# Will this change to a Trainium2 kernel pass its check?

The kernel runs 3 model parts in a row (loftr, citri, dsdec) on the 8 cores of one Trainium2 chip. It is written with Tile and Bass and kept as a source tree under src/, which a build step joins into one file. The check builds it, runs it in the instruction-level simulator with the race detector on, and compares the outputs with a reference. The source before the change passes.

## The change

~~~diff
--- a/src/citri/conv.py
+++ b/src/citri/conv.py
@@ -2,8 +2,8 @@
 from src.common.ops import OP, spread
 from src.common.gemm import product
 BANKS = (0, 1, 7)
-def diagonals(k, n, blocks):
-    k.nc.gpsimd.wait_ge(k.act, n.act)
+def diagonals(k, n, act, blocks):
+    k.nc.gpsimd.wait_ge(k.act, act)
     for b in blocks:
         taps = k.a.vc2[:, 0:88].rearrange("p (j b) -> p j b", b=8)[:, :, b]
         k.nc.gpsimd.affine_select(out=k.a.diag[:, b], in_=spread(taps, 2, 128), compare_op=OP.is_equal, fill=0.0, base=0,
--- a/src/citri/load.py
+++ b/src/citri/load.py
@@ -11,8 +11,7 @@
     consts.rows(k.nc.sync, k.small.citri, k.a.vr2b, [k.ins["citri_" + v] for v in ("g_a0", "b_a0", "b_up0", "b_down0", "b_sq0", "b_ex0", "ls0")])
 def taps(k, n):
     k.nc.tensor.wait_ge(k.small.taps, 16)
-    k.nc.tensor.wait_ge(k.dve, n.dve)
-    return consts.turn(k, n, k.a.vr2, 88, 7, k.a.vc2[:, 0:88])
+    return consts.turn(k, n, k.a.vr2, 88, 0, k.a.vc2[:, 0:88])
 def columns(k, n, bank):
     k.nc.tensor.wait_ge(k.small.citri, 112)
     n = consts.turn(k, n, k.a.vr2b, 49, bank, k.a.vc2[:, 88:137])
--- a/src/common/kernel.py
+++ b/src/common/kernel.py
@@ -5,7 +5,7 @@
 Counts = namedtuple("Counts", "pe act dve pool")
 START = Counts(0, 0, 0, 0)
 RING = 8
-SMALL = "gains taps citri dsdec edge x0 x1 loftr keys values latent bdown"
+SMALL = "gains taps citri dsdec edge x0 x1 loftr keys values queries latent bdown"
 SECTIONS = "state dense pair gate attend project mlp final"
 MARKS = "begun keep0 keep1 norm3 state gate kvs qs mixs os hid3 pair y0 y0r y1r h3 parts rows1 y1 out0 out1 out2 out3"
 ROWS = "y0 y1 fs"
--- a/src/loftr/load.py
+++ b/src/loftr/load.py
@@ -1,7 +1,7 @@
 import concourse.bass as bass
 from src.citri import load as citri
 from src.common import consts, stream
-from src.loftr.plan import WQ
+from src.loftr.plan import WO
 def weights(k, *names):
     tiles = dict(w_k=k.a.wk, w_v=k.a.wv, w_q=k.a.wq, w_o=k.a.wo, w_mup=k.a.wmup, w_mdown=k.a.wmdown)
     return [(tiles[name][:], k.ins["loftr_" + name].rearrange("(b p) c -> p b c", p=128), ()) for name in names]
@@ -18,7 +18,7 @@
     consts.edges(k, sp, pid)
     consts.rows(sp, k.small.loftr, a.vr1b, [ins["loftr_" + v] for v in ("g_m", "b_m", "b_mup", "b_mdown")])
     sp.wait_ge(k.small.values, 32)
-    stream.run(k, WQ, weights(k, "w_q"))
+    stream.run(k, WO, weights(k, "w_o"))
     consts.rows(act, k.small.gains, a.vr1, [ins["loftr_g_a"], ins["loftr_b_a"]])
     act.preload_act_table_set("natural_log_exp_and_others")
     act.wait_ge(k.dve, 2)
@@ -28,7 +28,10 @@
     bias(act, k.small.loftr, 2, "b_q")
     bias(act, k.small.loftr, 3, "b_o")
     citri.vectors(k)
+def queries(k):
+    ((out, src, _),) = weights(k, "w_q")
+    k.nc.scalar.dma_start(out=out, in_=src).then_inc(k.small.queries, 16)
 def columns(k, n):
     k.nc.tensor.wait_ge(k.small.loftr, 96)
-    return consts.turn(k, n, k.a.vr1b, 20, 3, k.a.vc1[:, 8:28])
+    return consts.turn(k, n, k.a.vr1b, 20, 7, k.a.vc1[:, 8:28])
 
--- a/src/loftr/oproj.py
+++ b/src/loftr/oproj.py
@@ -13,11 +13,11 @@
         ins = add(k, b, a.brow[:, 3, c], a.e0[:])
     ins.then_inc(k.pe, 1)
     return n._replace(pe=n.pe + 1)
-def run(k, n):
+def run(k, n, dve):
     nc, a = k.nc, k.a
     stream.wait(nc.tensor, k, WO)
     for h in range(2):
-        nc.tensor.wait_ge(k.dve, n.dve - 1 + h)
+        nc.tensor.wait_ge(k.dve, dve - 1 + h)
         for b in range(4):
             for i in (2 * h, 2 * h + 1):
                 ins = add(k, b, a.wo[:, i, b * 128:b * 128 + 128], a.mixT[:, i, :], stop=i == 3)
--- a/src/loftr/plan.py
+++ b/src/loftr/plan.py
@@ -1,8 +1,8 @@
-WQ, WO, WMUP, WMDOWN = 0, 1, 3, 8
+WO, WMUP, WMDOWN = 1, 3, 8
 STATE = (
-    "ident ones5 ones10 ones11 e0 eps edge x vr1 vr1b brow vc1 xh st1 mv1 rs1 hT neg ek kk vv qT sn sd wk wv wq vr2 vr2b "
+    "ident ones5 ones10 ones11 e0 eps edge x vr1 brow vc1 xh st1 mv1 rs1 hT neg ek kk vv qT sn sd wk wv wq wo vr2 vr2b vr1b "
 )
 DENSE = (
-    "ident eps edge vr2 vr2b gl lat0 lat1 lat2 lat3 latT0 latT1 latT2 wuk wq3 sall sn sd qT neg mixT brow wo x1b ones5 mu1 c1 c1q rs2 h2 gb1 vc1 wmup hid1 wmdown y0c y0o "
+    "ident eps e0 x edge vr1b vr2 vr2b gl lat0 lat1 lat2 lat3 latT0 latT1 latT2 wuk wq3 sall sn sd qT neg mixT brow wo x1b ones5 mu1 c1 c1q rs2 h2 gb1 vc1 wmup hid1 wmdown y0c y0o "
 )
 
--- a/src/loftr/query.py
+++ b/src/loftr/query.py
@@ -1,12 +1,10 @@
-from src.common import stream
 from src.common.ops import AF, OP
 from src.loftr.config import NP, SMALL
-from src.loftr.plan import WQ
 from src.common.gemm import block, product
 QUERIES = (4, 7)
 def project(k, n):
     nc, a = k.nc, k.a
-    stream.wait(nc.tensor, k, WQ)
+    nc.tensor.wait_ge(k.small.queries, 16)
     nc.tensor.wait_ge(k.small.loftr, 96)
     for h in range(2):
         for b in (2 * h, 2 * h + 1):
--- a/src/schedule.py
+++ b/src/schedule.py
@@ -28,6 +28,7 @@
         n = r = norm.rows(k, n, 0, s.act)
         consts.warm(k, 3, 24)
         n, ready = norm.blocks(k, n, 0, r.pe, g.act)
+        load.queries(k)
         n = s = norm.stats(k, n, 1)
         n = p = kv.first(k, n, 0, ready)
         n = u = norm.rows(k, n, 1, s.act)
@@ -49,8 +50,6 @@
         kv.state(k, f, 0, k.mark.state)
         n = kv.state(k, n, 1, k.mark.state)
         n = query.project(k, n)
-        n = load.columns(k, n)
-        n = oproj.begin(k, n)
         n = consts.means(k, n)
         close(k, n, "state")
     return n
@@ -63,16 +62,18 @@
 def second(k, n):
     a = k.a
     with section(k, "dense", "4567", plan1.DENSE + plan2.DENSE, ("begun", 1, "h3 y0r"), ("norm3", 1, "wup", "0123")):
-        k.nc.sync.wait_ge(k.dve, n.dve)
-        n = mlp.bias(k, n)
-        wo, up, rest = load.weights(k, "w_o", "w_mup", "w_mdown")
-        stream.run(k, plan1.WO, [wo, load3.cache(k, 0), *stream.pieces(up), load3.cache(k, 1), *stream.pieces(rest)])
-        n = load2.taps(k, n)
-        n = conv.diagonals(k, n, range(8))
-        n = down.begin(k, n)
+        k.nc.sync.wait_ge(k.dve, n.dve - 3)
+        up, rest = load.weights(k, "w_mup", "w_mdown")
+        stream.run(k, plan3.LAT[0], [load3.cache(k, 0), *stream.pieces(up), load3.cache(k, 1), *stream.pieces(rest)])
         n = state.total(k, n)
         n = query.mix(k, n)
-        n = o = oproj.run(k, n)
+        m = n
+        n = oproj.begin(k, n)
+        n = load.columns(k, load2.taps(k, n))
+        n = conv.diagonals(k, n, n.act - 1, range(8))
+        n = down.begin(k, n)
+        n = o = oproj.run(k, n, m.dve)
+        n = mlp.bias(k, n)
         late = []
         def more(n):
             late.extend((n.pe, ((0, 7, n.act - 1, 0),)))
~~~

## Review

The diff moves the w_q load out of the stream to a plain scalar-queue transfer and reorders the section named dense in src/schedule.py. This read, taken from the hunks in that file, asks in what order the sections state and dense call their steps.

~~~text
$ cat -n src/schedule.py | sed -n '1,80p'
1	from src.citri import conv, down, gate, pair, up
2	from src.citri import load as load2
3	from src.citri import norm as norm2
4	from src.citri import out as out2
5	from src.citri import plan as plan2
6	from src.common import consts, rows, stream
7	from src.common.kernel import START
8	from src.common.sections import close, section, solo
9	from src.dsdec import cache, context, final, latent, scores, vectors, weights
10	from src.dsdec import down as down3
11	from src.dsdec import load as load3
12	from src.dsdec import mlp as mlp3
13	from src.dsdec import oproj as oproj3
14	from src.dsdec import plan as plan3
15	from src.dsdec import query as query3
16	from src.loftr import kv, load, mlp, norm, oproj, out, query, state
17	from src.loftr import plan as plan1
18	def first(k):
19	    with section(k, "state", "01234567", plan1.STATE, ("state", 4, "ssend")):
20	        load.start(k)
21	        n = consts.fixed(k, START)
22	        n = kv.counts(k, state.blank(k, n))
23	        k.nc.tensor.wait_ge(k.dve, 1)
24	        consts.warm(k, 3, 38)
25	        n = g = norm.gains(k, n)
26	        consts.warm(k, 3, 8)
27	        n = s = norm.stats(k, n, 0)
28	        n = r = norm.rows(k, n, 0, s.act)
29	        consts.warm(k, 3, 24)
30	        n, ready = norm.blocks(k, n, 0, r.pe, g.act)
31	        n = s = norm.stats(k, n, 1)
32	        n = p = kv.first(k, n, 0, ready)
33	        n = u = norm.rows(k, n, 1, s.act)
34	        n = m = kv.low(k, n, 0, p.pe)
35	        n, ready = norm.blocks(k, n, 1, u.pe, g.act)
36	        n = e = kv.power(k, n, 0, m.dve)
37	        k.nc.tensor.wait_ge(k.pool, 3)
38	        n = p = kv.second(k, n, 0, ready)
39	        n = m = kv.low(k, n, 1, p.pe)
40	        n = kv.keys(k, n, 0, e.act)
41	        n = p = kv.first(k, n, 1)
42	        n = e = kv.power(k, n, 1, m.dve)
43	        n = kv.values(k, n, 0, p.pe)
44	        n = p = kv.second(k, n, 1)
45	        f = n
46	        n = kv.keys(k, n, 1, e.act)
47	        n = kv.values(k, n, 1, p.pe)
48	        consts.warm(k, 5, 4)
49	        kv.state(k, f, 0, k.mark.state)
50	        n = kv.state(k, n, 1, k.mark.state)
51	        n = query.project(k, n)
52	        n = load.columns(k, n)
53	        n = oproj.begin(k, n)
54	        n = consts.means(k, n)
55	        close(k, n, "state")
56	    return n
57	def between(k, b, bank):
58	    before = []
59	    def wait(n):
60	        before.append(n.pe)
61	        return cache.turned(k, n, b, (bank,))
62	    return wait, lambda n: cache.copied(k, n, b, (bank,), before[0], alone=True)
63	def second(k, n):
64	    a = k.a
65	    with section(k, "dense", "4567", plan1.DENSE + plan2.DENSE, ("begun", 1, "h3 y0r"), ("norm3", 1, "wup", "0123")):
66	        k.nc.sync.wait_ge(k.dve, n.dve)
67	        n = mlp.bias(k, n)
68	        wo, up, rest = load.weights(k, "w_o", "w_mup", "w_mdown")
69	        stream.run(k, plan1.WO, [wo, load3.cache(k, 0), *stream.pieces(up), load3.cache(k, 1), *stream.pieces(rest)])
70	        n = load2.taps(k, n)
71	        n = conv.diagonals(k, n, range(8))
72	        n = down.begin(k, n)
73	        n = state.total(k, n)
74	        n = query.mix(k, n)
75	        n = o = oproj.run(k, n)
76	        late = []
77	        def more(n):
78	            late.extend((n.pe, ((0, 7, n.act - 1, 0),)))
79	            return cache.turned(k, n, 1, late[1])
80	        n = mlp.norm(k, n, *between(k, 0, (3, 4, 0, 0)), more)
~~~

Lines 51-54 and 66-75 show the old order: columns and begin stood near the end of section state, and one stream.run from plan1.WO stood near the start of dense. The change streams w_o alone and then the rest from plan3.LAT[0]. This grep, from the stream.run calls of the diff, asks where stream numbers are defined, issued and awaited.

~~~text
$ grep -rnE 'stream\.|k\.stream|\bWQ\b|\bWO\b|LAT\b|WMUP|WMDOWN|def (run|wait|pieces)\b' src
src/citri/down.py:26:            stream.wait(nc.tensor, k, WDOWN)
src/citri/norm.py:4:def run(k, n, pe, fill):
src/citri/gate.py:20:    stream.wait(nc.tensor, k, WSQ)
src/citri/gate.py:39:    stream.wait(nc.tensor, k, WEX)
src/citri/conv.py:25:def run(k, n, ready):
src/citri/up.py:7:def run(k, n, own, dve=0, free=(), between=None):
src/citri/up.py:16:        ready = [[(k.dve, dve - 7 + i), stream.landed(k, WUP + b // 4)] if own and o == 0 else [] for i, b in enumerate(ORDER)]
src/schedule.py:59:    def wait(n):
src/schedule.py:69:        stream.run(k, plan1.WO, [wo, load3.cache(k, 0), *stream.pieces(up), load3.cache(k, 1), *stream.pieces(rest)])
src/schedule.py:86:        stream.run(k, plan2.WUP, [*load2.up(k), *(load3.cache(k, b) for b in range(2, 4))])
src/schedule.py:87:        stream.run(k, plan2.WDOWN, load2.second(k, o.pe))
src/schedule.py:88:        stream.run(k, plan3.WUK, [load3.keys(k), *load3.queries(k)])
src/schedule.py:125:        n = vectors.gains(k, n, k.a.wq3, 0, 384, *(stream.landed(k, plan3.WQ + i) for i in range(stream.PIECES)))
src/schedule.py:127:        stream.behind(k, 1)
src/schedule.py:128:        stream.run(k, plan2.WEX, [load2.excite(k)])
src/schedule.py:143:        stream.behind(k, 2)
src/schedule.py:144:        stream.run(k, plan3.LAT[4], load3.third(k))
src/schedule.py:164:        stream.behind(k, 3)
src/schedule.py:165:        stream.run(k, plan3.WUV + 1, load3.fourth(k))
src/schedule.py:199:def run(k):
src/schedule.py:205:    stream.release(k)
src/schedule.py:212:    stream.release(k)
src/schedule.py:219:    stream.release(k)
src/schedule.py:235:    stream.release(k)
src/schedule.py:237:        stream.behind(k, 4)
src/schedule.py:238:        stream.run(k, plan3.WDOWN, load3.sixth(k))
src/common/stream.py:2:def run(k, first, loads):
src/common/stream.py:11:def pieces(load):
src/common/stream.py:17:def wait(engine, k, i, count=1):
src/loftr/query.py:4:from src.loftr.plan import WQ
src/loftr/query.py:9:    stream.wait(nc.tensor, k, WQ)
src/loftr/mlp.py:4:from src.loftr.plan import WMDOWN, WMUP
src/loftr/mlp.py:31:    stream.wait(nc.tensor, k, WMUP, stream.PIECES)
src/loftr/mlp.py:45:    stream.wait(nc.tensor, k, WMDOWN, stream.PIECES)
src/loftr/plan.py:1:WQ, WO, WMUP, WMDOWN = 0, 1, 3, 8
src/loftr/load.py:4:from src.loftr.plan import WQ
src/loftr/load.py:21:    stream.run(k, WQ, weights(k, "w_q"))
src/loftr/oproj.py:3:from src.loftr.plan import WO
src/loftr/oproj.py:16:def run(k, n):
src/loftr/oproj.py:18:    stream.wait(nc.tensor, k, WO)
(54 lines in all)
~~~

The grep placed run, pieces and wait of the stream in src/common/stream.py and the old numbers WQ, WO, WMUP, WMDOWN as 0, 1, 3, 8; 14 of 54 lines were cut off. This read of that file asks how run numbers its loads, and what wait counts.

~~~text
$ cat -n src/common/stream.py | sed -n '1,50p'
1	from src.common.kernel import RING
2	def run(k, first, loads):
3	    sp = k.nc.sync
4	    for i, (out, src, credits) in enumerate(loads, first):
5	        if i >= RING:
6	            sp.wait_ge(k.ring[i % RING], 16 * (i // RING))
7	        for sem, value in credits:
8	            sp.wait_ge(sem, value)
9	        sp.dma_start(out=out, in_=src).then_inc(k.ring[i % RING], 16)
10	PIECES = 4
11	def pieces(load):
12	    out, src, credits = load
13	    m = out.shape[1] // PIECES
14	    return [(out[:, i * m:i * m + m], src[:, i * m:i * m + m], () if i else credits) for i in range(PIECES)]
15	def landed(k, i):
16	    return k.ring[i % RING], 16 * (i // RING + 1)
17	def wait(engine, k, i, count=1):
18	    for j in range(count):
19	        engine.wait_ge(*landed(k, i + j))
20	def release(k):
21	    k.tc.no_sync_barrier()
22	    k.nc.gpsimd.nop().then_inc(k.go, 1)
23	    k.tc.no_sync_barrier()
24	def behind(k, i):
25	    k.nc.sync.wait_ge(k.go, i)
~~~

Lines 4-9 number loads from first: load i increments ring[i % RING] by 16, and from 8 on the sync engine first waits for the earlier load of that slot. The change leaves load 0 unissued. From that, this grep asks who else increments, waits on or clears a ring semaphore.

~~~text
$ grep -rnE '\bring\b|RING|landed|stream\.wait|sem_clear|stream\.run' src
src/citri/down.py:26:            stream.wait(nc.tensor, k, WDOWN)
src/citri/gate.py:20:    stream.wait(nc.tensor, k, WSQ)
src/citri/gate.py:39:    stream.wait(nc.tensor, k, WEX)
src/citri/up.py:16:        ready = [[(k.dve, dve - 7 + i), stream.landed(k, WUP + b // 4)] if own and o == 0 else [] for i, b in enumerate(ORDER)]
src/schedule.py:69:        stream.run(k, plan1.WO, [wo, load3.cache(k, 0), *stream.pieces(up), load3.cache(k, 1), *stream.pieces(rest)])
src/schedule.py:86:        stream.run(k, plan2.WUP, [*load2.up(k), *(load3.cache(k, b) for b in range(2, 4))])
src/schedule.py:87:        stream.run(k, plan2.WDOWN, load2.second(k, o.pe))
src/schedule.py:88:        stream.run(k, plan3.WUK, [load3.keys(k), *load3.queries(k)])
src/schedule.py:125:        n = vectors.gains(k, n, k.a.wq3, 0, 384, *(stream.landed(k, plan3.WQ + i) for i in range(stream.PIECES)))
src/schedule.py:128:        stream.run(k, plan2.WEX, [load2.excite(k)])
src/schedule.py:144:        stream.run(k, plan3.LAT[4], load3.third(k))
src/schedule.py:165:        stream.run(k, plan3.WUV + 1, load3.fourth(k))
src/schedule.py:215:        rows.landed(k, out.every(k), k.far.y0, 3, (k.own.y0, 48), k.mark.y0)
src/schedule.py:238:        stream.run(k, plan3.WDOWN, load3.sixth(k))
src/schedule.py:245:        rows.landed(k, [k.y1[:, :]], k.far.y1, 2, (k.own.y1, 32), k.mark.y1)
src/common/stream.py:1:from src.common.kernel import RING
src/common/stream.py:5:        if i >= RING:
src/common/stream.py:6:            sp.wait_ge(k.ring[i % RING], 16 * (i // RING))
src/common/stream.py:9:        sp.dma_start(out=out, in_=src).then_inc(k.ring[i % RING], 16)
src/common/stream.py:15:def landed(k, i):
src/common/stream.py:16:    return k.ring[i % RING], 16 * (i // RING + 1)
src/common/stream.py:19:        engine.wait_ge(*landed(k, i + j))
src/common/rows.py:21:def landed(k, every, far, count, own, mark):
src/common/kernel.py:7:RING = 8
src/common/kernel.py:19:        self.ring = [tc.alloc_semaphore(f"ring{i}") for i in range(RING)]
src/loftr/query.py:9:    stream.wait(nc.tensor, k, WQ)
src/loftr/mlp.py:31:    stream.wait(nc.tensor, k, WMUP, stream.PIECES)
src/loftr/mlp.py:45:    stream.wait(nc.tensor, k, WMDOWN, stream.PIECES)
src/loftr/load.py:21:    stream.run(k, WQ, weights(k, "w_q"))
src/loftr/oproj.py:18:    stream.wait(nc.tensor, k, WO)
src/dsdec/down.py:7:        stream.wait(nc.tensor, k, WDOWN + o)
src/dsdec/query.py:10:    stream.wait(nc.tensor, k, WQ, stream.PIECES)
src/dsdec/mlp.py:28:        stream.wait(nc.tensor, k, load, stream.PIECES)
src/dsdec/cache.py:5:    stream.wait(k.nc.tensor, k, WUK)
src/dsdec/cache.py:17:                stream.wait(k.nc.tensor, k, LAT[first + i])
src/dsdec/cache.py:35:    stream.wait(nc.tensor, k, ROT)
src/dsdec/context.py:29:        stream.wait(nc.tensor, k, WUV + b)
src/dsdec/oproj.py:8:    stream.wait(nc.tensor, k, WO)
~~~

The new call in second starts at plan3.LAT[0], a name whose value no printed line shows, since the first grep was cut off. This grep, from that hunk of the diff, asks what number LAT[0] is and who waits by it.

~~~text
$ grep -rnE '\bLAT\b|WUK\b' src/dsdec
src/dsdec/plan.py:1:LAT, WUK, WQ, ROT, WUV, WO, WGATE, WUP, WDOWN = (2, 7, 14, 15, 24, 25), 18, 19, 26, 27, 31, 32, 36, 40
src/dsdec/cache.py:2:from src.dsdec.plan import LAT, ROT, WUK
src/dsdec/cache.py:5:    stream.wait(k.nc.tensor, k, WUK)
src/dsdec/cache.py:17:                stream.wait(k.nc.tensor, k, LAT[first + i])
~~~

The complete list shows ring increments at src/common/stream.py line 9, no clear, and LAT[0] is 2, so load 8 waits for ring[0]. Other outcomes could come sooner. From k.small and SMALL in the diff, this read asks how src/common/kernel.py allocates semaphores and tiles.

~~~text
$ cat -n src/common/kernel.py | sed -n '1,60p'
1	from collections import namedtuple
2	from types import SimpleNamespace
3	from src.common.arena import Arena
4	from src.common.ops import BF
5	Counts = namedtuple("Counts", "pe act dve pool")
6	START = Counts(0, 0, 0, 0)
7	RING = 8
8	SMALL = "gains taps citri dsdec edge x0 x1 loftr keys values latent bdown"
9	SECTIONS = "state dense pair gate attend project mlp final"
10	MARKS = "begun keep0 keep1 norm3 state gate kvs qs mixs os hid3 pair y0 y0r y1r h3 parts rows1 y1 out0 out1 out2 out3"
11	ROWS = "y0 y1 fs"
12	class Kernel:
13	    def __init__(self, tc, ins, outs):
14	        def sems(kind, names, **options):
15	            return SimpleNamespace(**{n: tc.alloc_semaphore(f"{kind}_{n}", **options) for n in names.split()})
16	        self.tc, self.nc, self.ins, self.outs = tc, tc.nc, ins, outs
17	        self.a = Arena(tc.nc)
18	        self.pe, self.act, self.dve, self.pool = (tc.alloc_semaphore(f"at_{n}") for n in Counts._fields)
19	        self.ring = [tc.alloc_semaphore(f"ring{i}") for i in range(RING)]
20	        self.go = tc.alloc_semaphore("go")
21	        self.small, self.fin, self.mark = sems("small", SMALL), sems("fin", SECTIONS), sems("mark", MARKS)
22	        self.far, self.sent, self.own = sems("far", ROWS, fresh=True), sems("sent", ROWS + " pair"), sems("own", "y0 y1")
23	        self.pair = sems("pair", "credit h3 parts", fresh=True)
24	        self.y1 = tc.nc.dram_tensor("y1_every", [1024, 1024], BF)
~~~

The list of LAT numbers opened with 2, which makes load 8 the seventh of the new run. From the section call in the hunk of src/schedule.py, this read of the module imported at line 8 asks how plan names become memory.

~~~text
$ cat -n src/common/sections.py | sed -n '1,70p'
1	CLOSERS = 4
2	def section(k, name, banks, names, *ready):
3	    done = {(getattr(k.fin, name), CLOSERS): k.a.pick(names, banks)} | {(getattr(k.mark, m), value): k.a.pick(*what) for m, value, *what in ready}
4	    return k.tc.tile_critical(name=name, done=done)
5	def solo(k, mark, *tensors):
6	    return k.tc.tile_critical(name=mark, done={(getattr(k.mark, mark), 1): list(tensors)})
7	def close(k, n, name):
8	    for engine, sem, count in ((k.nc.tensor, k.pe, n.pe), (k.nc.scalar, k.act, n.act), (k.nc.vector, k.dve, n.dve), (k.nc.gpsimd, k.pool, n.pool)):
9	        engine.wait_ge(sem, count)
10	        engine.nop().then_inc(getattr(k.fin, name), 1)
~~~

Lines 13-24 allocate each semaphore once, and sections lines 2-4 hold the named tiles with no address given. Arena, imported at src/common/kernel.py line 3, must place them. This grep asks in which lists vr1b, x, e0 and their possible neighbours are placed.

~~~text
$ grep -rnE . src/common/arena.py
1:from src.common.ops import BF, F32
2:BASE, END = 16640, 229344
3:BANKS = 8
4:def lay(base, *items):
5:    out = {}
6:    for name, shape, dtype in items:
7:        size = 4 if dtype == F32 else 2
8:        for n in shape[1:]:
9:            size *= n
10:        out[name] = (base, shape, dtype)
11:        base += -(-size // 32) * 32
12:    return out, base
13:CONST = [
14:    ("ident", [128, 128], BF), ("ones5", [128, 128], BF), ("ones10", [128, 128], BF), ("ones11", [128, 128], BF),
15:    ("e0", [128, 184], BF), ("edge", [128, 4], F32), ("eps", [128, 4], F32), ("brow", [128, 4, 512], BF),
16:    ("vr1", [8, 128], BF), ("vr1b", [20, 128], BF), ("vc1", [128, 28], F32), ("vr2", [88, 128], BF), ("vr2b", [57, 128], BF), ("vc2", [128, 145], F32),
17:    ("vr3", [36, 128], BF), ("vc3", [128, 36], F32), ("turn", [64, 64], BF),
18:    ("whose", [96, 2, 6], BF), ("cs", [64, 2], F32), ("csb", [64, 2], BF),
19:]
20:ACT1 = [
21:    ("x", [128, 2, 512], BF), ("xh", [128, 2, 512], BF), ("st1", [128, 2, 6], F32), ("mv1", [128, 2, 2], F32), ("rs1", [128, 2], F32),
22:    ("hT", [128, 4, 192], BF), ("neg", [128, 2, 512], F32), ("ek", [128, 2, 512], BF), ("kk", [128, 2, 512], BF), ("vv", [128, 2, 4, 129], BF),
23:    ("ssend", [128, 4, 65], BF), ("sall", [128, 8, 260], BF), ("sn", [128, 4, 128], BF), ("sd", [128, 4, 128], BF),
24:    ("qT", [128, 4, 184], BF), ("mixT", [128, 4, 184], BF), ("x1b", [128, 4, 184], BF), ("c1", [128, 4, 184], BF), ("c1q", [128, 4, 184], BF),
25:    ("mu1", [128, 184], F32), ("rs2", [128, 184], F32), ("h2", [128, 4, 185], BF), ("gb1", [128, 8], F32), ("hid1", [128, 8, 184], BF),
26:]
27:KEEP = [("y0c", [128, 4, 184], BF), ("y0o", [128, 4, 128], BF), ("y0r", [128, 2, 512], BF)]
28:ACT2 = [
29:    ("ub", [128, 8, 128], BF), ("c2", [128, 8, 128], BF), ("c2q", [128, 8, 128], BF), ("mu2", [128, 128], F32), ("rs3", [128, 128], F32),
30:    ("h3", [128, 8, 129], BF), ("gb2", [128, 8], F32), ("h3p", [128, 8, 129], BF),
31:    ("hid2", [128, 8, 2, 132], BF), ("pat", [128, 14], BF), ("precv", [128, 8, 128], BF), ("yT", [128, 8, 128], BF), ("ysb", [128, 8], BF),
32:    ("e2s", [128, 121], BF), ("e2r", [128, 8, 121], BF), ("sq", [128, 4], F32), ("sqb", [128, 1], BF), ("gl", [128, 3, 8], F32),
33:    ("y1T", [128, 8, 128], BF), ("y1r", [128, 1024], BF),
34:]
35:ACT3 = [
36:    ("x3f", [128, 8, 48], F32), ("x3", [128, 8, 48], BF), ("x3q", [128, 8, 48], BF), ("r3", [128, 48], F32), ("r3c", [48, 1], F32),
37:    ("qn", [128, 2, 48], BF), ("qr", [64, 2, 48], BF), ("qs", [128, 8, 10, 6], BF), ("qall", [128, 8, 10, 6], BF), ("qpad", [128, 5, 6, 32], BF),
38:    ("kvs", [48, 72], BF), ("kvall", [6, 8, 72], BF), ("latn", [6, 512], BF), ("lsq", [128, 24], BF), ("newg", [128, 4, 6], F32), ("lrs", [128, 6], F32), ("krt", [64, 6], BF),
39:    ("newT", [128, 5, 6], BF), ("P", [96, 2, 512], BF), ("smx", [96, 2, 6], F32), ("sown", [96, 2, 3], F32), ("snew", [96, 2], F32), ("dg", [96, 2, 96], BF), ("PT", [128, 2, 4, 96], BF), ("pn", [96, 2, 6], BF), ("PTn", [6, 2, 96], BF), ("ctxT", [128, 4, 96], BF),
40:    ("y2T", [128, 16, 48], BF), *((f"y2r{q}", [48, 512], BF) for q in range(4)), ("rotT", [64, 6, 512], BF),
(106 lines in all)
~~~

Placement goes through the arena module. From the tiles named in the plan hunk of the diff, this grep asks on which lines of src/ the tiles wo, wq, vr1b and e0 are declared.

~~~text
$ grep -rnE '\b(wo|wq|vr1b|e0|xh)\b *[=:(,]|"(wo|wq|vr1b|e0|wmdown|xh)"|^ *\(?"?(wo|vr1b) ' src
src/schedule.py:68:        wo, up, rest = load.weights(k, "w_o", "w_mup", "w_mdown")
src/schedule.py:69:        stream.run(k, plan1.WO, [wo, load3.cache(k, 0), *stream.pieces(up), load3.cache(k, 1), *stream.pieces(rest)])
src/common/arena.py:15:    ("e0", [128, 184], BF), ("edge", [128, 4], F32), ("eps", [128, 4], F32), ("brow", [128, 4, 512], BF),
src/common/arena.py:16:    ("vr1", [8, 128], BF), ("vr1b", [20, 128], BF), ("vc1", [128, 28], F32), ("vr2", [88, 128], BF), ("vr2b", [57, 128], BF), ("vc2", [128, 145], F32),
src/common/arena.py:21:    ("x", [128, 2, 512], BF), ("xh", [128, 2, 512], BF), ("st1", [128, 2, 6], F32), ("mv1", [128, 2, 2], F32), ("rs1", [128, 2], F32),
src/common/arena.py:48:W1 = [("wk", [128, 4, 512], BF), ("wv", [128, 4, 512], BF), ("wq", [128, 4, 512], BF), ("wo", [128, 4, 512], BF)]
src/common/arena.py:51:W2 = [("wmup", [128, 4, 1024], BF), ("wmdown", [128, 8, 512], BF)]
src/loftr/query.py:14:            ins = product(k, out, [(block(a.brow, 2, b), a.e0[:])] + [(block(a.wq, i, b), a.hT[:, i, 0:NP]) for i in range(4)])
src/loftr/load.py:6:    tiles = dict(w_k=k.a.wk, w_v=k.a.wv, w_q=k.a.wq, w_o=k.a.wo, w_mup=k.a.wmup, w_mdown=k.a.wmdown)
src/loftr/load.py:19:    consts.rows(sp, k.small.loftr, a.vr1b, [ins["loftr_" + v] for v in ("g_m", "b_m", "b_mup", "b_mdown")])
src/loftr/load.py:33:    return consts.turn(k, n, k.a.vr1b, 20, 3, k.a.vc1[:, 8:28])
~~~

The last grep showed shapes: wk, wv, wq and wo form list W1 at line 48, wmup and wmdown list W2 at line 51, but not where either list starts. This read of the rest of src/common/arena.py asks where both lists start, and so where wo and wmup lie.

~~~text
$ cat -n src/common/arena.py | sed -n '41,106p'
41	]
42	PSEND = [("psend", [128, 8, 128], BF)]
43	ACT3B = [
44	    ("mixs", [128, 16, 6], BF), ("mixall", [128, 8, 96], BF), ("os", [128, 2, 48], BF), ("oall", [128, 8, 96], BF),
45	    ("xn", [128, 16, 48], F32), ("xnq", [128, 16, 48], BF), ("xg2", [128, 16, 48], BF), ("r4", [128, 48], F32),
46	    ("gt", [128, 3, 48], F32), ("tt", [128, 3, 48], F32), ("ut", [128, 3, 48], F32), ("hid3", [128, 3, 48], BF), ("fs", [128, 96], BF),
47	]
48	W1 = [("wk", [128, 4, 512], BF), ("wv", [128, 4, 512], BF), ("wq", [128, 4, 512], BF), ("wo", [128, 4, 512], BF)]
49	W1B = [("wdown", [128, 8, 1024], BF)]
50	W1C = [("wupg", [128, 16, 384], BF)]
51	W2 = [("wmup", [128, 4, 1024], BF), ("wmdown", [128, 8, 512], BF)]
52	W2B = [("wgate", [128, 16, 384], BF), ("hidall", [128, 8, 144], BF), ("fall", [128, 8, 96], BF)]
53	W3 = [("wup", [128, 8, 1024], BF)]
54	W3B = [(f"wuv{b}", [128, 2048], BF) for b in range(4)]
55	W4 = [(f"latT{b}", [128, 4, 512], BF) for b in range(3)]
56	DIAG = [("diag", [128, 8, 11, 128], BF)]
57	DIAGB = [*((f"latT{b}", [128, 4, 512], BF) for b in range(3, 6)), ("wo3", [128, 16, 256], BF)]
58	LATE = [("wdown3", [128, 24, 256], BF)]
59	OWN = [("wq3", [128, 16, 384], BF), ("wsq", [128, 8, 128], BF), ("wex", [128, 1024], BF), *((f"lat{b}", [128, 4, 512], BF) for b in range(6)),
60	       ("rot", [128, 6, 4, 64], BF),
61	       ("wkv", [128, 16, 72], BF), ("wuk", [128, 4, 2, 128], BF), ("wukT", [128, 2, 512], BF)]
62	ROWS0 = [("yb", [128, 8, 512], BF), ("yc", [128, 2, 512], BF), ("ya", [128, 512], BF)]
63	def plan():
64	    spots, marks = {}, {}
65	    def put(mark, base, items, room=None):
66	        got, end = lay(base, *items)
67	        assert room is None or end <= base + room, (mark, end - base, room)
68	        spots.update(got)
69	        marks[mark] = end
70	        return end
71	    a = put("const", BASE, CONST)
72	    b = max(put("act1", a, ACT1), put("act3", a, ACT3))
73	    c = put("keep", b, KEEP)
74	    d = put("act2", c, ACT2)
75	    put("psend", spots["c2"][0], PSEND, 2048)
76	    put("act3b", c, ACT3B, 12832)
77	    e = put("w1", d, W1)
78	    put("w1b", d, W1B, e - d)
79	    put("w1c", d, W1C, e - d)
80	    f = put("w2", e, W2)
81	    put("w2b", e, W2B, f - e)
82	    h = put("w3", f, W3)
83	    put("w3b", f, W3B, h - f)
84	    f = put("w4", h, W4)
85	    g = put("diag", f, DIAG)
86	    put("diagb", f, DIAGB, g - f)
87	    put("own", g, OWN)
88	    put("late", g, LATE, 12288)
89	    put("rows0", spots["lat4"][0], ROWS0, 2 * 4096 + 3072)
90	    return spots, marks
91	class Arena:
92	    def __init__(self, nc):
93	        spots, marks = plan()
94	        0 and print({k: v - BASE for k, v in marks.items()}, "room", END - BASE)
95	        self.slab = nc.alloc_sbuf_tensor("slab", [128, (END - BASE) // 2 - 64], BF)
96	        for name, (offset, shape, dtype) in spots.items():
97	            setattr(self, name, nc.alloc_sbuf_tensor_at(name, shape, dtype, offset=offset))
98	        self.lat, self.latT, self.wuv = ([getattr(self, f"{name}{b}") for b in range(count)] for name, count in (("lat", 6), ("latT", 6), ("wuv", 4)))
99	        self.y2r = [getattr(self, f"y2r{q}") for q in range(4)]
100	        self.bank = [nc.alloc_psum_tensor(f"bank{i}", [128, 512], F32) for i in range(BANKS)]
101	    def pick(self, names, banks=""):
102	        return [getattr(self, n)[:] for n in names.split()] + [self.bank[int(b)][:] for b in banks]
103	    def f32(self, i):
104	        return self.bank[i][:]
105	    def bf(self, i):
106	        return self.bank[i][:].bitcast(BF)
~~~

The diff puts w_o on the stream at line 21 of src/loftr/load.py and adds a scalar transfer for w_q. This read of that file asks which wait stands ahead of line 21.

~~~text
$ cat -n src/loftr/load.py | sed -n '1,34p'
1	import concourse.bass as bass
2	from src.citri import load as citri
3	from src.common import consts, stream
4	from src.loftr.plan import WQ
5	def weights(k, *names):
6	    tiles = dict(w_k=k.a.wk, w_v=k.a.wv, w_q=k.a.wq, w_o=k.a.wo, w_mup=k.a.wmup, w_mdown=k.a.wmdown)
7	    return [(tiles[name][:], k.ins["loftr_" + name].rearrange("(b p) c -> p b c", p=128), ()) for name in names]
8	def start(k):
9	    a, ins, sp, act = k.a, k.ins, k.nc.sync, k.nc.scalar
10	    x, pid = ins["loftr_x"], sp.partition_id()
11	    def bias(engine, sem, i, name):
12	        engine.dma_start(out=a.brow[0:1, i, :], in_=ins["loftr_" + name].rearrange("(o c) -> o c", o=1)).then_inc(sem, 16)
13	    for at, tile, first, n in ((pid * 116 + 90, 0, 0, 128), ((pid * 12 + 90) % 96, 1, 0, 6), (pid * 12, 1, 6, 18), (pid * 32 + 1024, 1, 24, 32)):
14	        sp.dma_start(out=a.x[first:first + n, tile, :], in_=x[bass.ds(at, n), :]).then_inc((k.small.x0, k.small.x1)[tile], 16)
15	    (wk, wk_in, _), (wv, wv_in, _) = weights(k, "w_k", "w_v")
16	    sp.dma_start(out=wk, in_=wk_in).then_inc(k.small.keys, 16)
17	    sp.dma_start(out=wv, in_=wv_in).then_inc(k.small.values, 16)
18	    consts.edges(k, sp, pid)
19	    consts.rows(sp, k.small.loftr, a.vr1b, [ins["loftr_" + v] for v in ("g_m", "b_m", "b_mup", "b_mdown")])
20	    sp.wait_ge(k.small.values, 32)
21	    stream.run(k, WQ, weights(k, "w_q"))
22	    consts.rows(act, k.small.gains, a.vr1, [ins["loftr_g_a"], ins["loftr_b_a"]])
23	    act.preload_act_table_set("natural_log_exp_and_others")
24	    act.wait_ge(k.dve, 2)
25	    bias(act, k.small.keys, 0, "b_k")
26	    bias(act, k.small.values, 1, "b_v")
27	    consts.rows(act, k.small.taps, a.vr2, [ins["citri_taps0"]])
28	    bias(act, k.small.loftr, 2, "b_q")
29	    bias(act, k.small.loftr, 3, "b_o")
30	    citri.vectors(k)
31	def columns(k, n):
32	    k.nc.tensor.wait_ge(k.small.loftr, 96)
33	    return consts.turn(k, n, k.a.vr1b, 20, 3, k.a.vc1[:, 8:28])
~~~

List W1 places wo after wq and W2 places wmup beyond it; line 21 follows a wait on small.values. In the new dense, begin stands ahead of taps in bank 0 and of columns in bank 7. This read of src/loftr/oproj.py asks which banks begin leaves open.

~~~text
$ cat -n src/loftr/oproj.py | sed -n '1,45p'
1	from src.common import stream
2	from src.loftr.config import NP, TILES
3	from src.loftr.plan import WO
4	def add(k, b, w, x, start=False, stop=False, cols=slice(0, NP)):
5	    at = (b % 2) * NP
6	    return k.nc.tensor.matmul(k.a.f32(5 + b // 2)[:, at + cols.start:at + cols.stop], w, x, start=start, stop=stop, skip_group_check=True)
7	def begin(k, n):
8	    a = k.a
9	    for b in range(4):
10	        c = slice(b * 128, b * 128 + 128)
11	        for t, (first, m) in enumerate(TILES):
12	            add(k, b, a.x[:m, t, c], a.ident[:m, :m], start=b % 2 == 0 and t == 0, cols=slice(first, first + m))
13	        ins = add(k, b, a.brow[:, 3, c], a.e0[:])
14	    ins.then_inc(k.pe, 1)
15	    return n._replace(pe=n.pe + 1)
16	def run(k, n):
17	    nc, a = k.nc, k.a
18	    stream.wait(nc.tensor, k, WO)
19	    for h in range(2):
20	        nc.tensor.wait_ge(k.dve, n.dve - 1 + h)
21	        for b in range(4):
22	            for i in (2 * h, 2 * h + 1):
23	                ins = add(k, b, a.wo[:, i, b * 128:b * 128 + 128], a.mixT[:, i, :], stop=i == 3)
24	            if h and b % 2:
25	                ins.then_inc(k.pe, 1)
26	    return n._replace(pe=n.pe + 2)
~~~

Lines 6 and 9-13 of src/loftr/oproj.py show that begin opens banks 5 and 6, so taps in bank 0 and columns in bank 7 do not overwrite its sums. The ring[0] wait remains the deciding hazard; wait margins on dve and act were not opened. Does the run stop at that wait?

## Verdict

1. The change moves w_q from load 0 of the stream to a scalar-queue transfer on small.queries, streams w_o as load 1, and runs the rest from plan3.LAT[0], which is 2.
2. In src/common/stream.py lines 4-9, load i increments ring[i % 8] by 16, and load i >= 8 first makes sync wait for ring[i % 8] >= 16 * (i // 8). Before the change, w_q as load 0 gave ring[0] its first 16.
3. Now the loads number 2 for cache 0, 3-6 for the four pieces of up, 7 for cache 1, and 8-11 for the pieces of rest (w_mdown). Load 8 waits for ring[0] >= 16. The grep over src/ shows line 9 as the place that increments a ring, and no stream load 0 remains. The next user of ring[0] is load 8 itself, behind its own wait. Sync stops there, and src/loftr/mlp.py line 45 waits for w_mdown in vain.
4. Memory: src/common/arena.py lines 48 and 77 place wo behind wq in W1, and W2 starts after W1, so the early w_o overwrites none of the first section's tiles in that list.
5. Banks: begin uses 5 and 6 (src/loftr/oproj.py line 6), apart from 0 for taps and 7 for columns.
6. Open: the n.dve - 3 wait on sync, the n.act - 1 wait on gpsimd, and earlier users of banks 0 and 7. The starved ring[0] weighs most.

Forecast: deadlock.

## The check

~~~text
tile_stack_loftr_citri_dsdec.py: 49 modules, 1743 lines
E   concourse.bass_interp.DeadlockException: Deadlock detected!
Core 6 deadlocked waiting for Sem105 (ring0), sem=0 is_ge 16 in I-573
Core 6 deadlocked waiting for Sem105 (ring0), sem=0 is_ge 32 in I-863
Core 6 deadlocked waiting for Sem103 (at_dve), sem=54 is_ge 59 in I-937
Core 6 deadlocked waiting for Sem117 (small_dsdec), sem=0 is_ge 112 in I-854
Core 6 deadlocked waiting for Sem101 (at_pe), sem=37 is_ge 39 in I-910
(cores stuck: [0, 1, 2, 3, 4, 5, 6, 7]; every core's waits and its program are in check.log)
1 failed
~~~

## Finding the cause

The run stopped with ring0 at 0: I-573 waits for 16 and I-863 for 32, as the starved load 8 leads one to expect. One cure would be to give ring[0] its first 16. This grep, from small.queries in the diff, asks which lines of the changed source increment or await that semaphore.

~~~text
$ grep -rnE 'small\.queries|SMALL =|k\.ring\b' src
src/common/stream.py:6:            sp.wait_ge(k.ring[i % RING], 16 * (i // RING))
src/common/stream.py:9:        sp.dma_start(out=out, in_=src).then_inc(k.ring[i % RING], 16)
src/common/stream.py:16:    return k.ring[i % RING], 16 * (i // RING + 1)
src/common/kernel.py:8:SMALL = "gains taps citri dsdec edge x0 x1 loftr keys values queries latent bdown"
src/loftr/query.py:7:    nc.tensor.wait_ge(k.small.queries, 16)
src/loftr/config.py:1:EPS, EPS_MIX, SMALL = 1e-5, 1e-6, 2.0 ** -20
src/loftr/load.py:33:    k.nc.scalar.dma_start(out=out, in_=src).then_inc(k.small.queries, 16)
~~~

The run's message named instruction numbers without source lines for the ring0 waits. This grep of check.log, from that message, asks which of its lines name I-573, I-863 or ring0.

~~~text
$ grep -rnE 'I-573\b|I-863\b|ring0' check.log
18: Core 6 deadlocked waiting for Sem105 (ring0), sem=0 is_ge 16 in instruction I-573
19: Core 6 deadlocked waiting for Sem105 (ring0), sem=0 is_ge 32 in instruction I-863
90: I-922:  SP EventSemaphore wait:S[ring0]>=32 wait:S[at_pe]>=23  layer=timed_kernel
91: I-923:  SP DMACopy wait:S[fin_state]>=4 out=[dt.bfloat16@timed_kernel/wdown_212_set:[[8192, 128], [1024, 8], [1, 1024]]] in=[dt.bfloat16@citri_w_down0_set:[[1024, 128], [131072, 8], [1, 1024]]] queue=qSPDynamicHW mode=Copy oob_is_err=True cce_op=AluOpType.bypass single_packet=False ant_dge_precooked=True  update:S[
346: Core 1 deadlocked waiting for Sem105 (ring0), sem=0 is_ge 16 in instruction I-573
347: Core 1 deadlocked waiting for Sem105 (ring0), sem=0 is_ge 32 in instruction I-863
418: I-922:  SP EventSemaphore wait:S[ring0]>=32 wait:S[at_pe]>=23  layer=timed_kernel
419: I-923:  SP DMACopy wait:S[fin_state]>=4 out=[dt.bfloat16@timed_kernel/wdown_212_set:[[8192, 128], [1024, 8], [1, 1024]]] in=[dt.bfloat16@citri_w_down0_set:[[1024, 128], [131072, 8], [1, 1024]]] queue=qSPDynamicHW mode=Copy oob_is_err=True cce_op=AluOpType.bypass single_packet=False ant_dge_precooked=True  update:S
2549: Core 7 deadlocked waiting for Sem105 (ring0), sem=0 is_ge 16 in instruction I-573
2550: Core 7 deadlocked waiting for Sem105 (ring0), sem=0 is_ge 32 in instruction I-863
2721: I-922:  SP EventSemaphore wait:S[ring0]>=32 wait:S[at_pe]>=23  layer=timed_kernel
2722: I-923:  SP DMACopy wait:S[fin_state]>=4 out=[dt.bfloat16@timed_kernel/wdown_212_set:[[8192, 128], [1024, 8], [1, 1024]]] in=[dt.bfloat16@citri_w_down0_set:[[1024, 128], [131072, 8], [1, 1024]]] queue=qSPDynamicHW mode=Copy oob_is_err=True cce_op=AluOpType.bypass single_packet=False ant_dge_precooked=True  update:
2917: I-2462:  PE EventSemaphore wait:S[ring0]>=48  layer=timed_kernel
3285: I-2462:  PE EventSemaphore wait:S[ring0]>=48  layer=timed_kernel
3746: Core 4 deadlocked waiting for Sem105 (ring0), sem=0 is_ge 16 in instruction I-573
3747: Core 4 deadlocked waiting for Sem105 (ring0), sem=0 is_ge 32 in instruction I-863
4000: I-922:  SP EventSemaphore wait:S[ring0]>=32 wait:S[at_pe]>=23  layer=timed_kernel
4001: I-923:  SP DMACopy wait:S[fin_state]>=4 out=[dt.bfloat16@timed_kernel/wdown_212_set:[[8192, 128], [1024, 8], [1, 1024]]] in=[dt.bfloat16@citri_w_down0_set:[[1024, 128], [131072, 8], [1, 1024]]] queue=qSPDynamicHW mode=Copy oob_is_err=True cce_op=AluOpType.bypass single_packet=False ant_dge_precooked=True  update:
4706: Core 3 deadlocked waiting for Sem105 (ring0), sem=0 is_ge 16 in instruction I-573
4707: Core 3 deadlocked waiting for Sem105 (ring0), sem=0 is_ge 32 in instruction I-863
(128 lines in all)
~~~

By src/common/stream.py lines 6 and 16, 16 is the count that sync awaits before load 8, the first quarter of wmdown, and 32 the count that the tensor engine awaits for that load. The source grep found small.queries raised and awaited at one line each. Does giving that transfer ring[0] let the run finish?

The message names ring0 at 0: sync waits for 16 in I-573, the load of the first quarter of wmdown, and the tensor engine waits for 32 in I-863. src/common/stream.py line 6 makes load 8 wait until load 0 has raised ring[0] to 16. The change removed load 0: w_q now goes out at src/loftr/load.py line 33 and raises small.queries, so ring[0] stays at 0. Loads 1 to 7 go out, then load 8 stops sync, and all later loads stop behind it; the tensor engine, needing wmdown, stops too. Letting the scalar-queue transfer of w_q raise ring[0] by 16 restores the count. query.project then waits for ring[0], whose next increment, from load 8, follows sync's own wait for that 16.

~~~diff
--- a/src/common/kernel.py
+++ b/src/common/kernel.py
@@ -5,7 +5,7 @@
 Counts = namedtuple("Counts", "pe act dve pool")
 START = Counts(0, 0, 0, 0)
 RING = 8
-SMALL = "gains taps citri dsdec edge x0 x1 loftr keys values queries latent bdown"
+SMALL = "gains taps citri dsdec edge x0 x1 loftr keys values latent bdown"
 SECTIONS = "state dense pair gate attend project mlp final"
 MARKS = "begun keep0 keep1 norm3 state gate kvs qs mixs os hid3 pair y0 y0r y1r h3 parts rows1 y1 out0 out1 out2 out3"
 ROWS = "y0 y1 fs"
--- a/src/loftr/load.py
+++ b/src/loftr/load.py
@@ -30,7 +30,7 @@
     citri.vectors(k)
 def queries(k):
     ((out, src, _),) = weights(k, "w_q")
-    k.nc.scalar.dma_start(out=out, in_=src).then_inc(k.small.queries, 16)
+    k.nc.scalar.dma_start(out=out, in_=src).then_inc(k.ring[0], 16)
 def columns(k, n):
     k.nc.tensor.wait_ge(k.small.loftr, 96)
     return consts.turn(k, n, k.a.vr1b, 20, 7, k.a.vc1[:, 8:28])
--- a/src/loftr/query.py
+++ b/src/loftr/query.py
@@ -4,7 +4,7 @@
 QUERIES = (4, 7)
 def project(k, n):
     nc, a = k.nc, k.a
-    nc.tensor.wait_ge(k.small.queries, 16)
+    nc.tensor.wait_ge(k.ring[0], 16)
     nc.tensor.wait_ge(k.small.loftr, 96)
     for h in range(2):
         for b in (2 * h, 2 * h + 1):
~~~

The ring0 stop should disappear: load 8 should pass after w_q lands, and the later ring counts should match their loads again. The check likely passes; the remaining doubt is the dve and act margins that the change also moved, which were not read and could show as a data race.

~~~text
tile_stack_loftr_citri_dsdec.py: 49 modules, 1743 lines
Relative error of output 0 in the simulator: 2.717e-03
Relative error of output 1 in the simulator: 4.004e-03
Relative error of output 2 in the simulator: 4.572e-03
1 passed
~~~

The fix was run again with one part left out at a time (lines of the changed kernel):
- src/common/kernel.py:8: not needed, the check passes without it.
- src/loftr/load.py:33: needed; without it: E   concourse.bass_interp.DeadlockException: Deadlock detected!
- src/loftr/query.py:7: needed; without it: E   concourse.bass_interp.DeadlockException: Deadlock detected!

What is left of the fix, which passes:

~~~diff
--- a/src/loftr/load.py
+++ b/src/loftr/load.py
@@ -30,7 +30,7 @@
     citri.vectors(k)
 def queries(k):
     ((out, src, _),) = weights(k, "w_q")
-    k.nc.scalar.dma_start(out=out, in_=src).then_inc(k.small.queries, 16)
+    k.nc.scalar.dma_start(out=out, in_=src).then_inc(k.ring[0], 16)
 def columns(k, n):
     k.nc.tensor.wait_ge(k.small.loftr, 96)
     return consts.turn(k, n, k.a.vr1b, 20, 7, k.a.vc1[:, 8:28])
--- a/src/loftr/query.py
+++ b/src/loftr/query.py
@@ -4,7 +4,7 @@
 QUERIES = (4, 7)
 def project(k, n):
     nc, a = k.nc, k.a
-    nc.tensor.wait_ge(k.small.queries, 16)
+    nc.tensor.wait_ge(k.ring[0], 16)
     nc.tensor.wait_ge(k.small.loftr, 96)
     for h in range(2):
         for b in (2 * h, 2 * h + 1):
~~~

## Why

In src/common/stream.py, load i raises ring[i % 8] by 16, and from load 8 on sync first waits for the earlier load of that slot. The change took w_q, load 0, off the stream and let it raise small.queries. Nothing then gave ring[0] its first 16; load 8, the first quarter of wmdown, could not start, and the run ended in a deadlock with ring0 at 0 and waits for 16 and 32. With the scalar-queue transfer of w_q raising ring[0] and query.project waiting on it, the check passed; leaving out either part deadlocked again, though the lines printed for those two runs name no semaphore.

Read before the verdict: src/schedule.py:1-80, src/common/stream.py:1-50, src/common/kernel.py:1-60, src/common/sections.py:1-70, src/common/arena.py:41-106, src/loftr/load.py:1-34, src/loftr/oproj.py:1-45.
